# Will this change to a Trainium2 kernel pass its check?

The kernel runs 3 model parts in a row (tinystar, lstm, stablelm) on the 8 cores of one Trainium2 chip. It is written with Tile and Bass and kept as a source tree under src/, which a build step joins into one file. The check builds it, runs it in the instruction-level simulator with the race detector on, and compares the outputs with a reference. The source before the change passes.

## The change

~~~diff
--- a/src/common/norm.py
+++ b/src/common/norm.py
@@ -1,17 +1,25 @@
 from contextlib import nullcontext
 from src.common import moves
-from src.common.types import Act, Alu
+from src.common.types import BF16, Act, Alu
+STATS = 6
+def features(t):
+    n = 2 * (t.shape[-1] - STATS)
+    wide = t.bitcast(BF16)
+    return wide[:, 0:n] if len(t.shape) == 2 else wide[:, :, 0:n]
+def beside(t):
+    n = t.shape[-1] - STATS
+    return t[:, n:] if len(t.shape) == 2 else t[:, :, n:]
 def stats(s, chunks, p, eps):
     for i, x in enumerate(chunks):
         s.dve.mark(s.lanes.nc.vector.bn_stats(p.st[:, i, :], x))
-    finish_stats(s, p, eps)
-def finish_stats(s, p, eps):
+    finish_stats(s, p, eps, p.st)
+def finish_stats(s, p, eps, t, view=None):
     nc = s.lanes.nc
     s.dve.wait_self()
-    s.dve.mark(nc.vector.bn_aggr(p.mv[:], p.st[:]))
+    s.dve.mark(nc.vector.bn_aggr(p.mv[:], t[:] if view is None else view))
     s.dve.wait_self()
     s.dve.mark(nc.vector.tensor_scalar(p.rstd[:], p.mv[:, 1:2], eps, None, Alu.add))
-    s.hand(s.dve, p.rstd, p.st, p.mv)
+    s.hand(s.dve, p.rstd, t, p.mv)
 def power(lanes, c, p, send=None):
     with lanes.tc.issue_after(send.ins) if send is not None else nullcontext():
         lanes.nc.gpsimd.tensor_tensor(p.rstd[:], p.rstd[:], c.minus_half[:], Alu.pow)
--- a/src/duet.py
+++ b/src/duet.py
@@ -35,13 +35,16 @@
             for n in steps:
                 project.rows(s, self.arena, self.c, self.ls, n, 7, s.act)
         return piece
+    def rows_beside(self, s):
+        project.rows(s, self.arena, self.c, self.ls, 1, 7, s.dve)
     def first_rows(self, n):
         def piece(s):
-            project.rows(s, self.arena, self.c, self.ls, n, 7, s.dve)
+            if n == 0:
+                project.rows(s, self.arena, self.c, self.ls, n, 7, s.dve)
             project.first_rows(s, self.arena, self.ls, n, 6)
         return piece
-    def statistics(self, s):
-        heads.statistics(s, self.sl)
+    def turned(self, s):
+        heads.turned(s, self.arena, self.c, self.sl)
     def own_columns(self, s):
         load.own_input(s, self.c, self.sl, self.own)
     def qkv(self, part):
@@ -74,19 +77,19 @@
             (self.second_drive, self.pump(3), self.drive(1, low), self.turn(6)),
             (self.drive(1, high), self.own_inputs, self.columns, self.pump(2), self.first_rows(0), self.drive(2, low), self.turn(2), self.decode.prepare),
             (self.first_rows(1), self.pump(2, behind=True), self.drive(2, high), self.turn(4)),
-            (self.statistics, self.drive(3, low + high)),
-            (self.own_columns, self.pump(2), self.qkv(0), self.qkv(1), self.rotate),
-            (self.pump(4), self.queries, self.own_rows(2, 3), self.scores(0), self.rows(0)),
-            (self.pump(4), self.own_rows(4, 5), self.scores(1), self.scores(2), self.rows(1), self.weigh(0), self.weigh(1), self.rows(2), self.spread(0), self.spread(1)),
-            (self.scores(3), self.rows(3), self.weigh(2), self.weigh(3), self.qkv(2), self.mixed(0), self.mixed(1), self.spread(2),
-             self.taken(0), self.finished(0), self.spread(3), self.own_rows(6), self.mixed(2), self.mixed(3)),
+            (self.turned, self.qkv(0), self.qkv(1), self.rotate),
+            (self.own_columns, self.pump(4), self.queries, self.drive(3, low + high), self.scores(0), self.rows(0), self.own_rows(2)),
+            (self.pump(4), self.scores(1), self.scores(2), self.rows(1), self.weigh(0), self.weigh(1), self.rows(2), self.spread(0), self.spread(1),
+             self.own_rows(3)),
+            (self.pump(2), self.scores(3), self.rows(3), self.weigh(2), self.weigh(3), self.mixed(0), self.spread(2), self.spread(3), self.own_rows(4)),
+            (self.qkv(2), self.mixed(1), self.taken(0), self.finished(0), self.own_rows(5, 6), self.mixed(2), self.mixed(3)),
         )
     def sends(self):
         ls, sl, out = self.ls, self.sl, self.outputs
-        first = lambda cores, *rows: [lambda: self.exchange.to_first(*(out.rows(ls, i) for i in rows), kept=[out.tokens(ls, *cores)])]
-        steps = [first((0, 1)), first((2, 3)), [lambda: self.exchange.gather(sl.x[:], ls.first[:])], first((4,)), first((5,), 0), first((6,)),
-                 first((7,), 1) + [lambda: out.store_rows(0)]]
-        return steps + [[out.store_tokens, lambda: out.store_rows(1)]]
+        first = lambda n, *rows: [lambda: self.exchange.to_first(*(out.rows(ls, i) for i in rows), kept=[out.tokens(ls, n)])]
+        store = lambda *ns: [lambda: out.store_tokens(*ns)]
+        return (first(0), first(1), [lambda: self.exchange.gather(sl.x[:], ls.first[:])], first(2) + store(0, 1), first(3), first(4, 0) + store(2, 3),
+                first(5) + [lambda: out.store_rows(0)], store(4, 5))
     def run(self, outputs):
         self.outputs = outputs
         lanes, arena, c, ls, sl = self.lanes, self.arena, self.c, self.ls, self.sl
@@ -97,11 +100,13 @@
             load.small(s, self.ins, sl, self.vectors)
             self.keys.turn(s, 6)
         for n, (pieces, sends) in enumerate(zip(self.pieces(), self.sends())):
-            steps.run(lanes, arena, c, ls, n, self.exchange, pieces, sends)
-            if n == 3:
+            steps.run(lanes, arena, c, ls, n, self.exchange, pieces, sends, self.rows_beside if n == 2 else None)
+            if n == 2:
+                with Section(lanes, "statistics") as s:
+                    heads.statistics(s, sl)
                 norm.power(lanes, c, sl, self.exchange.cc.last_trigger)
                 with Section(lanes, "centre") as s:
-                    heads.turned(s, arena, c, sl)
+                    heads.centre(s, sl)
         with Section(lanes, "mix") as s:
             self.taken(1)(s)
             self.finished(1)(s)
@@ -110,11 +115,11 @@
             self.exchange.gather(sl.mixall[half][:].rearrange("p r u b -> p r (u b)"), sl.mixt[half][:].rearrange("p u b -> p (u b)"))
         output.run(lanes, arena, sl, 0)
         output.run(lanes, arena, sl, 1)
-        rows = [outputs.rows(ls, i) for i in (2, 3)]
+        rows = [outputs.rows(ls, i) for i in (1, 2, 3)]
         last = [(sl.y2all[half][part], sl.y2[half][part], lambda r, half=half, part=part: sl.y2all[half][part, r, :], range(8))
                 for half, part in enumerate((slice(0, 64), slice(64, 128)))]
-        self.exchange.to_first(rows[0], last[0], rows[1], last[1], settle=ls.y0[:])
-        for i in (2, 3):
+        self.exchange.to_first(*rows, *last, settle=ls.y0[:])
+        for i in (1, 2, 3):
             outputs.store_rows(i)
         for half in range(2):
             outputs.store_last(sl.y2all[half], half)
--- a/src/lstm/plan.py
+++ b/src/lstm/plan.py
@@ -1,4 +1,5 @@
 from src.common.types import BF16, F32, P
+from src.common.norm import STATS
 from src.lstm.config import AHEAD, FT, HID, KT, PER, SEQS, STEPS
 class Plan:
     def inputs(self, n, k):
@@ -31,5 +32,5 @@
         self.h0 = [keys.take(f"ls_h0{i}", [SEQS, HID // 2], BF16) for i in range(2)]
         late = arena.region("ring", skip=62 * 1024)
         self.c0 = late.take("ls_c0", [SEQS, P], BF16)
-        self.first = late.take("ls_first", [P, P], BF16)
+        self.first = late.take("ls_first", [P, P // 2 + STATS], F32)
 
--- a/src/lstm/project.py
+++ b/src/lstm/project.py
@@ -1,5 +1,6 @@
 import concourse.bass as bass
 from src.common import moves
+from src.common.norm import beside, features
 from src.common.types import P
 from src.lstm.config import AHEAD, FT, KT, PER, SEQS
 FIRST = (slice(0, SEQS), slice(SEQS, P))
@@ -31,7 +32,10 @@
     ps = arena.bank(bank)[part, 0:P]
     s.claim(s.pe, bank, ("rows", n))
     n = s.pe.mark(nc.tensor.matmul(ps, lhsT=p.natural[:, 0:part.stop - part.start], rhs=p.y1[0][:, n, :], start=True, stop=True))
-    s.give(bank, s.dve, moves.copy_after(s, s.dve, p.first[part, :], ps, (s.pe, n)))
+    out = p.first[part, :]
+    s.give(bank, s.dve, moves.copy_after(s, s.dve, features(out), ps, (s.pe, n)))
+    s.dve.wait_self()
+    s.dve.mark(nc.vector.bn_stats(beside(out), features(out)))
     s.hand(s.pe, p.y1[0])
     s.done(s.pe, p.natural, arena.pairs[bank // 2])
     s.hand(s.dve, p.first)
--- a/src/lstm/steps.py
+++ b/src/lstm/steps.py
@@ -1,29 +1,31 @@
 from src.common.order import Section
 from src.common.warm import warm
 from src.lstm import cell
-def run(lanes, arena, c, p, n, exchange, pieces, after):
+from src.lstm.config import OUT
+def run(lanes, arena, c, p, n, exchange, pieces, after, beside=None):
     i, t = divmod(n, 2)
     with Section(lanes, f"step{n}") as s:
         s.early(s.pe, arena.pairs[i % 2])
         s.early(s.act, p.gate, p.prod, arena.pairs[i % 2])
         s.early(s.dve, p.gate, p.prod, *p.cell, p.send[t])
+        state = p.state[n - 1] if n else p.h0t
         if n == 0:
             for q in cell.ORDER:
-                cell.back(s, arena, p, 0, 0, q, p.h0t)
+                cell.back(s, arena, p, 0, 0, q, state)
             warm(s, arena, 4, c.ident[:], p.w_back[:, 0, :], 8)
             s.done(s.pe, c.ident)
-            def add(q):
+        def add(q):
+            if q == OUT and beside:
+                beside(s)
+            if n == 0:
                 cell.drive(s, arena, c, p, 0, (q,), (0,))
                 return s.pe.n
-            state = p.h0t
-        else:
-            state = p.state[n - 1]
-            add = lambda q: s.pe.mark(cell.back(s, arena, p, i, t, q, state))
+            return s.pe.mark(cell.back(s, arena, p, i, t, q, state))
         cell.advance(s, arena, p, i, t, add)
         s.give(p.w_back.name, s.pe)
-        s.done(s.pe, p.w_back, arena.pairs[i % 2])
-        s.done(s.pe, state)
+        s.done(s.pe, p.w_back, state, arena.pairs[i % 2])
         s.sp.wait(s.dve, s.dve.n)
+        lanes.nc.sync.nop()
         for piece in pieces:
             piece(s)
     exchange.gather(p.state[n][:], p.send[t][:])
--- a/src/outputs.py
+++ b/src/outputs.py
@@ -1,20 +1,24 @@
 from src.common.types import BF16, P
 from src.lstm.config import SEQS, STEPS
 from src.tinystar.config import D
+TOKENS = ((0, 1), (2, 3), (4,), (5,), (6,), (7,))
 class Outputs:
     def __init__(self, nc, outs, pid):
         self.nc, self.outs, self.pid = nc, outs, pid
-        self.y0 = nc.dram_tensor("y0all", [P, 8, D], BF16)
+        self.y0 = {cores: nc.dram_tensor(f"y0all{cores[0]}", [P, len(cores), D], BF16) for cores in TOKENS}
         self.y1 = [nc.dram_tensor(f"y1all{i}", [SEQS, 2, 8 * P], BF16) for i in range(STEPS // 2)]
     def buffers(self):
-        return [self.y0[:, :, :], *(t[:, :, :] for t in self.y1)]
-    def tokens(self, ls, *cores):
-        return self.y0[:, cores[0]:cores[-1] + 1, :], ls.y0[:], lambda r: self.y0[:, r, :], cores
+        return [t[:, :, :] for t in (*self.y0.values(), *self.y1)]
+    def tokens(self, ls, n):
+        cores = TOKENS[n]
+        return self.y0[cores][:, :, :], ls.y0[:], lambda r: self.y0[cores][:, r - cores[0], :], cores
     def rows(self, ls, i):
         return self.y1[i][:, :, :], ls.y1[i][:], lambda r: self.y1[i][:, :, r * P:(r + 1) * P], range(8)
-    def store_tokens(self):
-        self.nc.sync.dma_start(out=self.outs[0].rearrange("(i c) d -> i c d", c=8), in_=self.y0[:, :, :], max_dma_last_dim=512,
-                               cond=self.pid < 1)
+    def store_tokens(self, *ns):
+        for n in ns:
+            cores = TOKENS[n]
+            rows = self.outs[0].rearrange("(i c) d -> i c d", c=8)[:, cores[0]:cores[-1] + 1, :]
+            self.nc.sync.dma_start(out=rows, in_=self.y0[cores][:, :, :], max_dma_last_dim=512, cond=self.pid < 1)
     def store_rows(self, i):
         for t in range(2):
             first = (2 * i + t) * SEQS
--- a/src/schedule.py
+++ b/src/schedule.py
@@ -33,7 +33,7 @@
         for load in loads:
             load.over(slots[slot])
     return [*first, *second[:3], w_back, w_in, h0a, h0b, b_in, w_own, *second[3:], c0, *values[:2], *keys[:12], *w_q, *keys[12:15], *w_v, *w_k,
-            keys[15], *values[2:12], *w_o, *values[12:]]
+            keys[15], *values[2:8], *values[10:12], *w_o, *values[8:10], *values[12:]]
 def run(tc, ins, outs):
     nc = tc.nc
     arena, lanes = Arena(nc), Lanes(tc, DMAS)
--- a/src/stablelm/heads.py
+++ b/src/stablelm/heads.py
@@ -4,17 +4,17 @@
 TURNED = (range(0, 5), range(5, 8))
 def twice(h):
     return (*TURNED[h], *(8 + k for k in TURNED[h]))
-def halves(p):
-    x = p.x[:].rearrange("b r n -> b (r n)")
-    return [x[:, h * 512:(h + 1) * 512] for h in range(2)]
 def statistics(s, p):
-    norm.stats(s, halves(p), p, EPS)
-    s.hand(s.dve, p.x)
+    norm.finish_stats(s, p, EPS, p.x, norm.beside(p.x[:]))
+def centre(s, p):
+    out, x = p.xn[:].rearrange("p (r n) -> p r n", n=P), norm.features(p.x[:])
+    for h in range(2):
+        norm.centre(s, out[:, 4 * h:4 * h + 4], x[:, 4 * h:4 * h + 4], p)
+    s.done(s.dve, p.mv, p.rstd, p.xn, p.x)
 def turned(s, arena, c, p):
-    ready = [norm.centre(s, p.xn[:, h * 512:(h + 1) * 512], x, p) for h, x in enumerate(halves(p))]
-    s.done(s.dve, p.mv, p.rstd, p.xn, p.x)
     for h, lane in enumerate((s.dve, s.act)):
-        n = norm.turn(s, c, 6 + h, arena.bank16(6 + h), [p.xn[:, k * P:(k + 1) * P] for k in TURNED[h]], max(ready))
+        s.claim(s.pe, 6 + h)
+        n = moves.turn(s, c, arena.bank16(6 + h), [p.xn[:, k * P:(k + 1) * P] for k in TURNED[h]])
         lane.wait(s.pe, n)
         scaled(s, lane, arena, p, h)
     s.done(s.pe, p.xn, c.ident, arena.pairs[3])
--- a/src/stablelm/load.py
+++ b/src/stablelm/load.py
@@ -1,4 +1,5 @@
 import concourse.bass as bass
+from src.common import norm
 from src.common.stream import Load, split
 from src.common.types import P, Alu
 from src.stablelm.config import CHUNK, E, GROUPS, KT, OWN, PER
@@ -38,6 +39,6 @@
     halves = (slice(0, KT // 2), slice(KT // 2, KT))
     return [[Load(t, *split(t[:, ks], view(name, ks), 4)) for ks in halves] for t, name in zip((*p.w, p.w_o), "qkvo")]
 def own_input(s, c, p, lane):
-    src = p.x[:].rearrange("b (q r) n -> b q (r n)", r=2)[:, bass.ds(c.pid % 4, 1), :]
-    s.load(lane, p.xown[:], src.rearrange("b q n -> b (q n)"), p.xown, p.x)
+    src = norm.features(p.x[:]).rearrange("b (q r) n -> b q r n", r=2)[:, bass.ds(c.pid % 4, 1)]
+    s.load(lane, p.xown[:].rearrange("b (r n) -> b r n", r=2), src.rearrange("b q r n -> b (q r) n"), p.xown, p.x)
 
--- a/src/stablelm/plan.py
+++ b/src/stablelm/plan.py
@@ -1,4 +1,5 @@
 from src.common.types import BF16, F32, P
+from src.common.norm import STATS
 from src.stablelm.config import BATCH, CHUNK, GROUPS, HALF, HEADS, KT, OWN, PER, ROT, RUN
 KB = 1024
 VALUES = (("ring", 45 * KB), ("ring", 18 * KB), ("ring", 27 * KB), ("ring", 36 * KB), ("raw", 0), ("ring", 0), ("keys", 0), ("keys", 8 * KB))
@@ -22,9 +23,8 @@
         places = [(name, skip + at) for name, skip in VALUES for at in (0, 4 * KB)]
         self.values = [arena.region(name, skip=skip).take(f"sl_v{i}", [P, CHUNK, RUN], BF16) for i, (name, skip) in enumerate(places)]
         early = arena.region("act")
-        self.x = early.take("sl_x", [P, 8, P], BF16)
+        self.x = early.take("sl_x", [P, 8, P // 2 + STATS], F32)
         self.xown = early.take("sl_xown", [P, OWN], BF16)
-        self.st = early.take("sl_st", [P, 2, 6], F32)
         self.mv = early.take("sl_mv", [P, 2], F32)
         self.rstd = early.take("sl_rstd", [P, 1], F32)
         self.stat = early.take("sl_stat", [P, 8, GROUPS], F32)
--- a/src/tinystar/ffn.py
+++ b/src/tinystar/ffn.py
@@ -43,7 +43,7 @@
     awake(4)
     s.pe.wait(s.dve, s.dve.n)
     awake(2)
-    norm.finish_stats(s, p, EPS)
+    norm.finish_stats(s, p, EPS, p.st)
     s.pe.wait(s.dve, s.dve.n)
     awake(2)
 def up(s, arena, p, l, weights, side, counts):
~~~

## Review

The change replaces sl_x by a tile that carries statistics beside the features, moves pieces among the steps and splits y0all. First question: how does src/duet.py order the pieces before the change?

~~~text
$ cat -n src/duet.py | sed -n '1,80p'
1	from src.common import norm
2	from src.common.order import Section
3	from src.common.types import Act
4	from src.common.warm import warm
5	from src.lstm import cell, project, start, steps
6	from src.stablelm import attend, heads, load, output
7	class Duet:
8	    def __init__(self, lanes, arena, c, ls, sl, keys, stream, exchange, ins, vectors):
9	        self.lanes, self.arena, self.c, self.ls, self.sl, self.stream, self.exchange = lanes, arena, c, ls, sl, stream, exchange
10	        self.keys, self.decode = keys, attend.Decode(lanes.nc, arena, c, sl)
11	        self.own, self.vectors, self.ins = lanes.dma(), vectors, ins
12	    def turn(self, n):
13	        return lambda s: self.keys.turn(s, n)
14	    def pump(self, n, behind=False):
15	        def piece(s):
16	            if behind:
17	                s.sp.wait(s.dve, s.dve.n)
18	            self.stream.pump(s, n)
19	        return piece
20	    def drive(self, i, quarters, step=(0, 1)):
21	        return lambda s: cell.drive(s, self.arena, self.c, self.ls, i, quarters, step)
22	    def second_drive(self, s):
23	        self.drive(0, range(4), (1,))(s)
24	    def columns(self, s):
25	        load.columns(s, self.arena, self.c, self.sl, 4)
26	    def warm(self, n):
27	        def piece(s):
28	            warm(s, self.arena, 5, self.c.ident[:], self.ls.w_back[:, 0, :], n)
29	            s.done(s.pe, self.c.ident)
30	        return piece
31	    def own_inputs(self, s):
32	        project.own_columns(s, self.c, self.ls, s.dve)
33	    def own_rows(self, *steps):
34	        def piece(s):
35	            for n in steps:
36	                project.rows(s, self.arena, self.c, self.ls, n, 7, s.act)
37	        return piece
38	    def first_rows(self, n):
39	        def piece(s):
40	            project.rows(s, self.arena, self.c, self.ls, n, 7, s.dve)
41	            project.first_rows(s, self.arena, self.ls, n, 6)
42	        return piece
43	    def statistics(self, s):
44	        heads.statistics(s, self.sl)
45	    def own_columns(self, s):
46	        load.own_input(s, self.c, self.sl, self.own)
47	    def qkv(self, part):
48	        return lambda s: heads.project(s, self.arena, self.c, self.sl, part)
49	    def rotate(self, s):
50	        heads.rotate(s, self.sl)
51	    def queries(self, s):
52	        heads.spread(s, self.arena, self.c, self.sl, self.decode)
53	    def scores(self, g):
54	        return lambda s: self.decode.scores(s, g)
55	    def rows(self, *groups):
56	        return lambda s: self.decode.rows(s, *groups)
57	    def weigh(self, g):
58	        return lambda s: self.decode.weigh(s, g)
59	    def spread(self, g):
60	        return lambda s: self.decode.spread(s, g)
61	    def mixed(self, g):
62	        return lambda s: self.decode.mix(s, g)
63	    def taken(self, half):
64	        def piece(s):
65	            self.decode.take(s, 2 * half)
66	            self.decode.take(s, 2 * half + 1)
67	            self.decode.new_weights(s, half)
68	        return piece
69	    def finished(self, half):
70	        return lambda s: self.decode.finish(s, half)
71	    def pieces(self):
72	        low, high = (0, 1), (2, 3)
73	        return (
74	            (self.second_drive, self.pump(3), self.drive(1, low), self.turn(6)),
75	            (self.drive(1, high), self.own_inputs, self.columns, self.pump(2), self.first_rows(0), self.drive(2, low), self.turn(2), self.decode.prepare),
76	            (self.first_rows(1), self.pump(2, behind=True), self.drive(2, high), self.turn(4)),
77	            (self.statistics, self.drive(3, low + high)),
78	            (self.own_columns, self.pump(2), self.qkv(0), self.qkv(1), self.rotate),
79	            (self.pump(4), self.queries, self.own_rows(2, 3), self.scores(0), self.rows(0)),
80	            (self.pump(4), self.own_rows(4, 5), self.scores(1), self.scores(2), self.rows(1), self.weigh(0), self.weigh(1), self.rows(2), self.spread(0), self.spread(1)),
~~~

Lines 71 to 80 show the lists of pieces, with statistics in step 3 before the change. The rows of rows_beside now run inside step 2 ahead of the OUT quarter. How does Section in src/common/order.py treat done, hand, early, claim and give?

~~~text
$ cat -n src/common/order.py | sed -n '1,80p'
1	class Lane:
2	    def __init__(self, engine, sem):
3	        self.engine, self.sem, self.n, self.seen = engine, sem, 0, {}
4	    def mark(self, inst, by=1):
5	        inst.then_inc(self.sem, by)
6	        self.n += by
7	        return self.n
8	    def wait(self, other, n):
9	        if n > self.seen.get(other, 0):
10	            self.engine.wait_ge(other.sem, n)
11	            self.seen[other] = n
12	    def wait_self(self):
13	        self.wait(self, self.n)
14	class Lanes:
15	    def __init__(self, tc, dmas):
16	        nc = tc.nc
17	        self.tc, self.nc = tc, nc
18	        self.spare = [tc.alloc_semaphore(f"dma{i}") for i in range(dmas)]
19	        self.pe = Lane(nc.tensor, tc.alloc_semaphore("lane_pe"))
20	        self.act = Lane(nc.scalar, tc.alloc_semaphore("lane_act"))
21	        self.dve = Lane(nc.vector, tc.alloc_semaphore("lane_dve"))
22	        self.pool = Lane(nc.gpsimd, tc.alloc_semaphore("lane_pool"))
23	        self.sp = Lane(nc.sync, None)
24	        self.dmas = []
25	    def dma(self):
26	        lane = Lane(None, self.spare.pop(0))
27	        self.dmas.append(lane)
28	        return lane
29	class Section:
30	    def __init__(self, lanes, name):
31	        self.lanes, self.name, self.keys, self.credits, self.arrivals = lanes, name, {}, {}, {}
32	        self.ends, self.hands, self.banks = {}, [], {}
33	        self.pe, self.act, self.dve, self.pool, self.sp = lanes.pe, lanes.act, lanes.dve, lanes.pool, lanes.sp
34	    def _all(self):
35	        return [self.pe, self.act, self.dve, self.pool, self.sp, *self.lanes.dmas]
36	    def __enter__(self):
37	        for lane in self._all():
38	            lane.n, lane.seen = 0, {}
39	        self.guard = self.lanes.tc.tile_critical(name=self.name, done=self.keys)
40	        self.guard.__enter__()
41	        return self
42	    def done(self, lane, *tensors):
43	        self.banks.update({(lane, t.name): (lane.n, t) for t in tensors if t.name.startswith("banks")})
44	        self.ends.setdefault(lane, {}).update((t.name, t) for t in tensors if not t.name.startswith("banks"))
45	    def hand(self, lane, *tensors, skip=0):
46	        self.hands.append((lane, lane.n + skip, tensors))
47	    def alone(self, c, lane, *tensors):
48	        self.hand(lane, *tensors)
49	        lane.mark(lane.engine.copy(c.spark[:], c.minus_half[:]) if lane is self.act else lane.engine.engine_nop())
50	    def early(self, lane, *tensors):
51	        lane.engine.clobber_nop([lane.engine.lower_ap(t[:]) for t in tensors])
52	    def give(self, what, lane, n=None):
53	        self.credits.setdefault(what, []).append((lane, lane.n if n is None else n))
54	    def claim(self, lane, *what):
55	        for one in what:
56	            for other, n in self.credits.pop(one, ()):
57	                lane.wait(other, n)
58	    def arrived(self, lane, tensor):
59	        for dma, n in self.arrivals.get(tensor.name, ()):
60	            lane.wait(dma, n)
61	    def load(self, lane, out, in_, *tensors, engine=None, run=None):
62	        cap = {"max_dma_last_dim": run} if run else {}
63	        n = lane.mark((engine or self.lanes.nc.sync).dma_start(out=out, in_=in_, **cap), 16)
64	        if tensors:
65	            self.done(lane, *tensors)
66	        return n
67	    def __exit__(self, *args):
68	        if args[0] is None:
69	            for (lane, _), (n, bank) in self.banks.items():
70	                self.keys.setdefault((lane.sem, n), []).append(bank[:])
71	            for lane, n, tensors in self.hands:
72	                self.keys.setdefault((lane.sem, min(n, lane.n)), []).extend(t[:] for t in tensors)
73	            for lane in self._all():
74	                if lane.n:
75	                    self.keys.setdefault((lane.sem, lane.n), []).extend(t[:] for t in self.ends.get(lane, {}).values())
76	        return self.guard.__exit__(*args)
~~~

What does the cell do in src/lstm/cell.py: which waits, banks and order of quarters meet the new rows_beside piece?

~~~text
$ cat -n src/lstm/cell.py | sed -n '1,80p'
1	from src.common.types import P, Act, Alu
2	from src.lstm.config import CELL, FORGET, FT, IN, KT, OUT, SEQS
3	ORDER = (FORGET, IN, CELL, OUT)
4	def gate(arena, i, t, q):
5	    bank = t if q in (FORGET, CELL) else 1 - t
6	    return arena.bank(2 * (i % 2) + bank)[:, q * SEQS:(q + 1) * SEQS]
7	def fold(s, p):
8	    both = p.w_in[:, 0:2, :]
9	    s.dve.mark(s.lanes.nc.vector.tensor_tensor(both, both, p.w_in[:, FT:KT, :], Alu.add))
10	    s.hand(s.dve, p.w_in)
11	def drive(s, arena, c, p, i, quarters, steps=(0, 1)):
12	    nc = s.lanes.nc
13	    s.claim(s.pe, ("gates", i % 2))
14	    for q in quarters:
15	        for t in steps:
16	            out = gate(arena, i, t, q)
17	            for k in range(FT):
18	                nc.tensor.matmul(out, lhsT=p.w_in[:, k, q * P:(q + 1) * P], rhs=p.inputs(2 * i + t, k), start=i > 0 and q == IN and k == 0, stop=False,
19	                                 skip_group_check=True)
20	            last = nc.tensor.matmul(out, lhsT=p.b_in[:, q * P:(q + 1) * P], rhs=c.ones[:, 0:SEQS], start=False, stop=False, skip_group_check=True)
21	    s.pe.mark(last)
22	    s.done(s.pe, p.w_in, p.b_in, *(p.xt[min(2 * i + t, 1)] for t in steps), c.ones, arena.pairs[i % 2])
23	def back(s, arena, p, i, t, q, state):
24	    for k in range(KT):
25	        last = s.lanes.nc.tensor.matmul(gate(arena, i, t, q), lhsT=p.w_back[:, k, q * P:(q + 1) * P], rhs=state[:, k, :],
26	                                        start=i + t == 0 and q in (FORGET, IN) and k == 0, stop=k == KT - 1, skip_group_check=True)
27	    return last
28	def advance(s, arena, p, i, t, add):
29	    nc = s.lanes.nc
30	    old, new = p.cell[t], p.cell[1 - t]
31	    over = {CELL: FORGET, OUT: IN}
32	    read = {}
33	    for q in ORDER:
34	        if q in over:
35	            s.pe.wait(s.act, read[over[q]])
36	        s.act.wait(s.pe, add(q))
37	        read[q] = s.act.mark(nc.scalar.activation(p.gate[:, q, :], gate(arena, i, t, q), Act.Tanh, scale=1.0 if q == CELL else 0.5))
38	        if q == FORGET:
39	            s.dve.wait(s.act, read[q])
40	            s.dve.mark(nc.vector.scalar_tensor_tensor(p.prod[:, 1, :], p.gate[:, q, :], 1.0, old[:], Alu.add, Alu.mult))
41	        if q == CELL:
42	            s.dve.wait(s.act, read[q])
43	            s.dve.mark(nc.vector.scalar_tensor_tensor(p.prod[:, 0, :], p.gate[:, IN, :], 1.0, p.gate[:, q, :], Alu.add, Alu.mult))
44	            s.dve.wait_self()
45	            summed = s.dve.mark(nc.vector.tensor_tensor(p.prod[:, 1, :], p.prod[:, 0, :], p.prod[:, 1, :], Alu.add))
46	    s.give(("gates", i % 2), s.act)
47	    s.done(s.act, arena.pairs[i % 2])
48	    s.act.wait(s.dve, summed)
49	    n = s.act.mark(nc.scalar.activation(p.prod[:, 0, :], p.prod[:, 1, :], Act.Tanh, scale=0.5))
50	    s.dve.wait(s.act, read[OUT])
51	    s.dve.mark(nc.vector.tensor_scalar(p.gate[:, OUT, :], p.gate[:, OUT, :], 0.5, 0.5, Alu.mult, Alu.add))
52	    s.dve.wait_self()
53	    s.dve.mark(nc.vector.tensor_scalar(new[:], p.prod[:, 1, :], 0.5, None, Alu.mult))
54	    s.dve.wait(s.act, n)
55	    s.hand(s.act, p.gate, p.prod)
56	    s.dve.mark(nc.vector.tensor_tensor(p.send[t][:], p.gate[:, OUT, :], p.prod[:, 0, :], Alu.mult))
57	    s.hand(s.dve, p.send[t])
58	    s.hand(s.dve, p.gate, p.prod, *p.cell, skip=1)
~~~

cell.py line 3 shows OUT last, and the rows stand on the tensor engine ahead of it. Hazard named: drive(3) after pump(4) may read overwritten inputs. What order and placement does src/schedule.py give?

~~~text
$ cat -n src/schedule.py | sed -n '1,75p'
1	from src.common.arena import Arena
2	from src.common.consts import Consts
3	from src.common.exchange import Exchange
4	from src.common.order import Lanes
5	from src.common.stream import RING, Stream, split
6	from src.duet import Duet
7	from src.outputs import Outputs
8	from src.lstm import load as lstm_load
9	from src.lstm import start as lstm_start
10	from src.lstm.config import STEPS
11	from src.lstm.plan import Plan as LstmPlan
12	from src.stablelm import load as stablelm_load
13	from src.stablelm.keys import Keys
14	from src.stablelm.plan import Plan as StablelmPlan
15	from src.tinystar import layers as tinystar
16	from src.tinystar import load as tinystar_load
17	from src.tinystar.plan import Plan as TinystarPlan
18	SENDS = 2 + 2 * 2 + 2 + STEPS + 6 + 1 + STEPS // 2 + 2 + 2 + 1
19	DMAS = RING + 5
20	def all_loads(ins, c, ts, ls, sl):
21	    first, second = tinystar_load.loads(ins, ts, 0), tinystar_load.loads(ins, ts, 1)
22	    keys = stablelm_load.cache(sl.raw, ins["stablelm_k_past"], lambda out, src: split(out, src, 4))
23	    values = stablelm_load.cache(sl.values, ins["stablelm_v_past"], lambda out, src: split(out, src, 4))
24	    w_q, w_k, w_v, w_o = stablelm_load.weights(ins, sl)
25	    slots = ts.slots.tensors
26	    for i, load in enumerate(values[12:]):
27	        load.over(sl.keys[i])
28	    for i, slot in ((0, 5), (2, 2), (4, 3), (6, 4)):
29	        for load in values[i:i + 2]:
30	            load.over(slots[slot])
31	    w_back, w_in, h0a, h0b, c0, b_in, w_own = lstm_load.loads(ins, c, ls)
32	    for slot, loads in ((0, w_q), (1, w_k), (6, (c0, *w_v))):
33	        for load in loads:
34	            load.over(slots[slot])
35	    return [*first, *second[:3], w_back, w_in, h0a, h0b, b_in, w_own, *second[3:], c0, *values[:2], *keys[:12], *w_q, *keys[12:15], *w_v, *w_k,
36	            keys[15], *values[2:12], *w_o, *values[12:]]
37	def run(tc, ins, outs):
38	    nc = tc.nc
39	    arena, lanes = Arena(nc), Lanes(tc, DMAS)
40	    ts, ls, sl = TinystarPlan(arena), LstmPlan(arena), StablelmPlan(arena)
41	    stream = Stream(lanes)
42	    def first(s, c):
43	        tinystar_load.first(s, ins, c, ts, lanes.dma())
44	    c = Consts(lanes, arena, first, (*ts.rows, ls.b_in, sl.bias))
45	    outputs = Outputs(nc, outs, c.pid)
46	    stream.add(all_loads(ins, c, ts, ls, sl))
47	    keys, vectors = Keys(sl), [lanes.dma() for _ in range(2)]
48	    buffers = [*(t[:] for t in (*ts.kvall, *ts.htx, ts.partx, *ls.xt, *ls.state, sl.x, *sl.mixall, *sl.y2all)), *outputs.buffers()]
49	    with Exchange(tc, SENDS, buffers) as exchange:
50	        hand_over = lambda s, ready: lstm_start.turned(s, arena, c, ls, ready)
51	        tinystar.run(lanes, arena, c, ts, stream, exchange, ins, vectors, ls.y0, hand_over, keys)
52	        Duet(lanes, arena, c, ls, sl, keys, stream, exchange, ins, vectors[0]).run(outputs)
~~~

Where does the lstm plan place w_in, xt, xown, the state tiles, c0 and first?

~~~text
$ cat -n src/lstm/plan.py | sed -n '1,40p'
1	from src.common.types import BF16, F32, P
2	from src.lstm.config import AHEAD, FT, HID, KT, PER, SEQS, STEPS
3	class Plan:
4	    def inputs(self, n, k):
5	        src = self.xt[0] if n == 0 else self.xt[1]
6	        return src[:].rearrange("p r (n f b) -> p n f r b", f=FT, b=PER)[:, max(n - 1, 0), k]
7	    def __init__(self, arena):
8	        early = arena.region("act", skip=3072)
9	        self.xt = [early.take(f"ls_xt{i}", [P, 8, n * FT * PER], BF16) for i, n in enumerate(AHEAD)]
10	        act = arena.region("act", skip=12 * 1024)
11	        self.state = [act.take(f"ls_state{i}", [P, KT, SEQS], BF16) for i in range(STEPS)]
12	        h0t = act.at
13	        self.h0t = act.take("ls_h0t", [P, KT, SEQS], BF16)
14	        self.xown = arena.place("ls_xown", [P, STEPS, SEQS], BF16, h0t)
15	        act = arena.region("act", skip=36 * 1024)
16	        self.send = [act.take(f"ls_send{i}", [P, SEQS], BF16) for i in range(2)]
17	        self.cell = [act.take(f"ls_cell{i}", [P, SEQS], F32) for i in range(2)]
18	        self.gate = act.take("ls_gate", [P, 4, SEQS], F32)
19	        self.prod = act.take("ls_prod", [P, 2, SEQS], F32)
20	        self.xsend = act.take("ls_xsend", [P, STEPS, FT, PER], BF16)
21	        self.y1 = [act.take(f"ls_y1{i}", [SEQS, 2, P], BF16) for i in range(4)]
22	        self.y0 = arena.region("act", skip=46080).take("y0", [P, FT * P], BF16)
23	        const = arena.region("const", skip=11 * 1024)
24	        self.w_own = const.take("ls_w_own", [P, KT, P], BF16)
25	        self.b_in = const.take("ls_b_in", [P, 5 * P], BF16)
26	        self.natural = const.take("ls_natural", [SEQS, SEQS], BF16)
27	        raw = arena.region("raw")
28	        self.w_in = raw.take("ls_w_in", [P, KT, 4 * P], BF16)
29	        self.w_back = raw.take("ls_w_back", [P, KT, 4 * P], BF16)
30	        keys = arena.region("keys", skip=60 * 1024 + P)
31	        self.h0 = [keys.take(f"ls_h0{i}", [SEQS, HID // 2], BF16) for i in range(2)]
32	        late = arena.region("ring", skip=62 * 1024)
33	        self.c0 = late.take("ls_c0", [SEQS, P], BF16)
34	        self.first = late.take("ls_first", [P, P], BF16)
~~~

Where does the stablelm plan place x, the weights, the values and the other tiles of the act region?

~~~text
$ cat -n src/stablelm/plan.py | sed -n '1,75p'
1	from src.common.types import BF16, F32, P
2	from src.stablelm.config import BATCH, CHUNK, GROUPS, HALF, HEADS, KT, OWN, PER, ROT, RUN
3	KB = 1024
4	VALUES = (("ring", 45 * KB), ("ring", 18 * KB), ("ring", 27 * KB), ("ring", 36 * KB), ("raw", 0), ("ring", 0), ("keys", 0), ("keys", 8 * KB))
5	class Plan:
6	    def __init__(self, arena):
7	        const = arena.region("const", skip=14 * KB + 512)
8	        self.rows = const.take("sl_rows", [2 * KT, P], BF16)
9	        self.vec = const.take("sl_vec", [P, 2 * KT], F32)
10	        self.bias = const.take("sl_bias", [P, 3 * OWN], BF16)
11	        self.cs16 = const.take("sl_cs16", [P, 4, ROT], BF16)
12	        self.cs = const.take("sl_cs", [P, 4, ROT], F32)
13	        self.stack = const.take("sl_stack", [P, OWN // HEADS], BF16)
14	        self.place = const.take("sl_place", [P, PER], F32)
15	        self.quarter = const.take("sl_quarter", [P, GROUPS], F32)
16	        self.w = [arena.region("ring", skip=skip * KB).take(f"sl_w{n}", [P, KT, OWN], BF16) for n, skip in (("q", 0), ("k", 9), ("v", 54))]
17	        self.w_o = arena.region("ring", skip=9 * KB).take("sl_w_o", [P, KT, OWN], BF16)
18	        keys = arena.region("keys")
19	        self.keys = [keys.take(f"sl_k{i}", [P, CHUNK, P, 2], BF16) for i in range(BATCH // CHUNK)]
20	        keys = arena.region("keys", skip=P)
21	        self.raw = [keys.take(f"sl_raw{i}", [P, CHUNK, RUN], BF16) for i in range(BATCH // CHUNK)]
22	        places = [(name, skip + at) for name, skip in VALUES for at in (0, 4 * KB)]
23	        self.values = [arena.region(name, skip=skip).take(f"sl_v{i}", [P, CHUNK, RUN], BF16) for i, (name, skip) in enumerate(places)]
24	        early = arena.region("act")
25	        self.x = early.take("sl_x", [P, 8, P], BF16)
26	        self.xown = early.take("sl_xown", [P, OWN], BF16)
27	        self.st = early.take("sl_st", [P, 2, 6], F32)
28	        self.mv = early.take("sl_mv", [P, 2], F32)
29	        self.rstd = early.take("sl_rstd", [P, 1], F32)
30	        self.stat = early.take("sl_stat", [P, 8, GROUPS], F32)
31	        self.ht = arena.region("act", skip=26112).take("sl_ht", [P, KT, P], BF16)
32	        early = arena.region("act", skip=26112 + 4 * KB)
33	        self.qkv = early.take("sl_qkv", [P, 3 * OWN], F32)
34	        self.rot = early.take("sl_rot", [P, 2, 8 * 2 * ROT], F32)
35	        self.qd = early.take("sl_qd", [P, OWN], BF16)
36	        self.qx = early.take("sl_qx", [P, 2, HEADS, BATCH], BF16)
37	        assert early.at <= arena.region("act", skip=36 * KB).at
38	        late = arena.region("act", skip=8 * KB)
39	        self.y2all = [late.take(f"sl_y2all{i}", [P, 8, OWN], BF16) for i in range(2)]
40	        self.xn = arena.region("act", skip=43904).take("sl_xn", [P, HALF], BF16)
41	        dead = arena.region("const", skip=2 * KB)
42	        self.scores = dead.take("sl_scores", [P, GROUPS, P], F32)
43	        self.back = dead.take("sl_back", [P, GROUPS, P], BF16)
44	        self.weights = dead.take("sl_weights", [P, GROUPS, P], BF16)
45	        self.px = [dead.take(f"sl_px{g}", [P, 2, 8, PER], BF16) for g in range(GROUPS)]
46	        self.conv = dead.take("sl_conv", [P, 2, P], F32)
47	        assert dead.at <= arena.region("const", skip=11 * KB).at
48	        late = arena.region("act", skip=16 * KB)
49	        self.m1 = late.take("sl_m1", [P, HEADS, P], BF16)
50	        self.mix32 = late.take("sl_mix32", [P, OWN], F32)
51	        self.mixb = late.take("sl_mixb", [P, OWN], BF16)
52	        self.mixt = [late.take(f"sl_mixt{i}", [P, 2, P // 2], BF16) for i in range(2)]
53	        self.y2 = [late.take(f"sl_y2{i}", [P, OWN], BF16) for i in range(2)]
54	        late = arena.region("act", skip=3 * KB)
55	        self.mixall = [late.take(f"sl_mixall{i}", [P, 8, 2, P // 2], BF16) for i in range(2)]
~~~

Schedule lines 35 to 36 put values[8:12] before w_o; plan lines 4 and 22 place value 8 at raw 0, the place of ls_w_in (lstm plan line 28), and value 9 at raw 4 KB. What do the decode pieces in src/stablelm/attend.py claim, give and read?

~~~text
$ cat -n src/stablelm/attend.py | sed -n '1,80p'
1	from src.common import moves
2	from src.common.types import P, Act, Alu, Axis
3	from src.stablelm.config import CHUNK, E, HEADS, OWN, PARTS, PER, SCALE
4	from src.stablelm.heads import regroup
5	SCORES = MIX = (4, 5, 0, 1)
6	class Decode:
7	    def __init__(self, nc, arena, c, p):
8	        self.nc, self.arena, self.c, self.p = nc, arena, c, p
9	        self.counts = {}
10	    def note(self, s, lane, *key):
11	        self.counts.setdefault((s, *key), []).append((lane, lane.n))
12	    def follow(self, s, lane, *key):
13	        for other, n in self.counts.get((s, *key), ()):
14	            lane.wait(other, n)
15	    def prepare(self, s):
16	        for t in (self.p.qx, *self.p.px):
17	            s.dve.mark(self.nc.vector.memset(t[:], 0.0))
18	        s.done(s.dve, self.p.qx, *self.p.px)
19	    def scores(self, s, g):
20	        nc, p, bank = self.nc, self.p, SCORES[g]
21	        s.claim(s.pe, bank)
22	        ps = self.arena.bank(bank)[:, 0:P].rearrange("p (h b) -> p h b", b=PER)
23	        for keys in p.keys[PARTS * g:PARTS * (g + 1)]:
24	            s.claim(s.pe, ("turned", keys.name))
25	        self.follow(s, s.pe, "queries")
26	        for b in range(g * PER, (g + 1) * PER):
27	            keys = p.keys[b // CHUNK]
28	            for t in range(2):
29	                last = nc.tensor.matmul(ps[:, :, b % PER], lhsT=keys[:, b % CHUNK, :, t], rhs=p.qx[:, t, :, b], start=b % PER + t == 0,
30	                                        stop=b % PER + t == PER, skip_group_check=True)
31	        s.pe.mark(last)
32	        self.note(s, s.pe, "scored", g)
33	        for keys in p.keys[PARTS * g:PARTS * (g + 1)]:
34	            s.give(keys.name, s.pe)
35	        s.done(s.pe, p.qx, self.arena.pairs[bank // 2], *p.keys[PARTS * g:PARTS * (g + 1)])
36	    def turned_scores(self, g):
37	        return self.arena.bank(SCORES[g])[:, P:2 * P]
38	    def rows(self, s, *groups):
39	        p, counts = self.p, []
40	        for g in groups:
41	            self.follow(s, s.act, "scored", g)
42	            counts.append(moves.copy(s, s.act, p.scores[:, g, :], self.arena.bank(SCORES[g])[:, 0:P]))
43	            s.done(s.act, p.scores, self.arena.pairs[SCORES[g] // 2])
44	        for g, n in zip(groups, counts):
45	            s.pe.wait(s.act, n)
46	            s.pe.mark(self.nc.tensor.transpose(self.turned_scores(g), p.scores[:, g, :], self.c.ident32[:]))
47	            self.note(s, s.pe, "rows", g)
48	            s.done(s.pe, p.scores, self.arena.pairs[SCORES[g] // 2], self.c.ident32)
49	    def weigh(self, s, g):
50	        nc, p, pair = self.nc, self.p, self.arena.pairs[SCORES[g] // 2]
51	        col = lambda i: p.stat[:, i, g:g + 1]
52	        self.follow(s, s.dve, "rows", g)
53	        s.dve.mark(nc.vector.reduce_max(col(1), self.turned_scores(g), axis=Axis.X))
54	        s.dve.wait_self()
55	        n = s.dve.mark(nc.vector.tensor_scalar(col(1), col(1), col(0), -SCALE, Alu.max, Alu.mult))
56	        s.act.wait(s.dve, n)
57	        s.act.mark(nc.scalar.activation(p.weights[:, g, :], self.turned_scores(g), Act.Exp, bias=col(1), scale=SCALE, accum_out=col(3)))
58	        s.act.mark(nc.scalar.activation(col(2), col(0), Act.Exp, bias=col(1), scale=SCALE))
59	        s.give(SCORES[g], s.act)
60	        self.note(s, s.act, "weighed", g)
61	        s.done(s.dve, p.stat, pair)
62	        s.done(s.act, p.stat, p.weights, pair)
63	    def spread(self, s, g):
64	        nc, p = self.nc, self.p
65	        col = lambda i: p.stat[:, i, g:g + 1]
66	        self.follow(s, s.dve, "weighed", g)
67	        s.dve.mark(nc.vector.tensor_tensor(col(4), col(3), col(2), Alu.add))
68	        s.dve.wait_self()
69	        s.dve.mark(nc.vector.reciprocal(col(4), col(4)))
70	        s.dve.wait_self()
71	        s.dve.mark(nc.vector.tensor_scalar(p.weights[:, g, :], p.weights[:, g, :], col(4), None, Alu.mult))
72	        s.dve.mark(nc.vector.tensor_tensor(col(5), col(2), col(4), Alu.mult))
73	        s.dve.wait_self()
74	        s.dve.mark(nc.vector.transpose(p.back[:, g, :], p.weights[:, g, :]))
75	        s.dve.wait_self()
76	        src = p.back[:, g, :].rearrange("p (r s b) -> p r s b", r=2, s=2)
77	        out = p.px[g][:].rearrange("p r (h s) b -> p h r s b", s=2)
78	        s.act.wait(s.dve, s.dve.n)
79	        for h in range(HEADS):
80	            rows = slice(h * PER, (h + 1) * PER)
~~~

Attend line 5 maps scores(2) to bank 0; the diff puts it in step 5, whose gates are in banks 0 and 1 by cell line 6, and claim finds no credit for 0. cell lines 31 to 35 wait per bank. Do docs judge PSUM races by bank or by bytes?

~~~text
$ grep -rnE '[Bb]ank.*(race|conflict|granul|same|concurr|collision)|(race|conflict|granul|collision).*[Bb]ank' docs
(library or docs, not printed)
~~~

What are the integer constants of the quarters in src/lstm/config.py, which give the columns of each gate?

~~~text
$ grep -rnE = src/lstm/config.py
1:STEPS, SEQS, HID = 8, 96, 1024
2:KT = HID // 128
3:FT = 6
4:FIRST_I, PER = 32, 12
5:IN, FORGET, CELL, OUT = range(4)
6:AHEAD = (1, STEPS - 1)
~~~

docs memories/02-psum.md line 206 says that the detector judges two engines by bank and quadrant, whatever the bytes; attend.py printed no wait on the gates in scores. Is that rule about order or about simulated time?

~~~text
$ cat -n docs/trainium-docs/memories/02-psum.md | sed -n '181,212p'
(library or docs, not printed)
~~~

Does Tile insert waits between instructions inside tile_critical, or is the body left to the author's semaphores?

~~~text
$ grep -rnE tile_critical docs/trainium-docs/programming-models
(library or docs, not printed)
~~~

Which credits and claims over the whole of src name a bank number or the gates, so that a credit for bank 0 in step 5 can be found or excluded?

~~~text
$ grep -rnE '\.(give|claim)\(' src
src/tinystar/project.py:47:        s.claim(s.pe, bank)
src/tinystar/project.py:58:            s.give(bank, lane)
src/tinystar/project.py:78:        s.claim(s.pe, 5)
src/tinystar/attend.py:37:        self.claim(bank, *([bank + 1] if m > 1 else []))
src/tinystar/attend.py:58:        self.claim(3)
src/tinystar/attend.py:70:        self.claim(bank)
src/tinystar/attend.py:91:            self.claim(bank)
src/tinystar/attend.py:112:        self.claim(3)
src/tinystar/attend.py:158:                    a.claim(bank)
src/tinystar/load.py:39:    s.give(bank, s.dve, s.dve.mark(nc.vector.tensor_copy(p.vec[l][:, B_KV:B_KV + 1], ps[:, HEADS:n])))
src/common/norm.py:21:    s.claim(s.pe, bank)
src/common/warm.py:2:    s.claim(s.pe, bank)
src/common/stream.py:17:            s.give(t.name, s.pe)
src/common/stream.py:40:            s.claim(s.sp, *load.names)
src/lstm/project.py:13:    s.give(p.xown.name, lane)
src/lstm/project.py:18:    s.claim(s.pe, bank, p.xown.name)
src/lstm/project.py:25:    s.give(bank, lane, k)
src/lstm/project.py:26:    s.give(("rows", n), lane, k)
src/lstm/project.py:32:    s.claim(s.pe, bank, ("rows", n))
src/lstm/project.py:34:    s.give(bank, s.dve, moves.copy_after(s, s.dve, p.first[part, :], ps, (s.pe, n)))
src/lstm/cell.py:13:    s.claim(s.pe, ("gates", i % 2))
src/lstm/cell.py:46:    s.give(("gates", i % 2), s.act)
src/lstm/steps.py:23:        s.give(p.w_back.name, s.pe)
src/stablelm/attend.py:21:        s.claim(s.pe, bank)
src/stablelm/attend.py:24:            s.claim(s.pe, ("turned", keys.name))
src/stablelm/attend.py:34:            s.give(keys.name, s.pe)
src/stablelm/attend.py:59:        s.give(SCORES[g], s.act)
src/stablelm/attend.py:87:        s.claim(s.pe, bank)
src/stablelm/attend.py:107:            s.give(MIX[g], lane)
src/stablelm/attend.py:114:        s.claim(s.pe, 6)
src/stablelm/attend.py:115:        s.give(6, s.dve, regroup(s, self.p, self.arena.bank(6), self.p.stat[:, 5, :], self.p.stat[:, 6, :], half, rows))
src/stablelm/attend.py:121:        s.claim(s.pe, 2 + half)
src/stablelm/attend.py:129:        s.claim(s.dve, "qkv")
src/stablelm/attend.py:136:        s.claim(s.pe, 7)
src/stablelm/attend.py:140:        s.give(7, s.dve, moves.copy_after(s, s.dve, p.mixt[half][:].rearrange("p u b -> p (u b)"), out, (s.pe, n)))
src/stablelm/heads.py:26:    s.give(6 + h, lane)
src/stablelm/heads.py:27:    s.give(("ht", h), lane)
src/stablelm/heads.py:32:    s.claim(s.pe, bank)
src/stablelm/heads.py:35:        s.claim(s.pe, ("ht", h))
src/stablelm/heads.py:39:    s.give(p.w[n].name, s.pe, k)
(48 lines in all)
~~~

Docs showed that Tile adds no waits between the instructions of a tile_critical body and that unordered accesses by two engines to one bank and quadrant count as a conflict even at other bytes. The grep printed 40 of the 48 give and claim lines; the credit after the gates bears the name ("gates", i % 2) (cell.py:46), and the credit that weigh gives for SCORES[g] (attend.py:59) comes after scores(2) in step 5. Does the check report the bank 0 conflict of step 5?

## Verdict

1. The change moves scores(2) from step 6 to step 5. attend.py line 5 gives it bank 0. In step 5, i=2 and t=1, so cell.py line 6 puts IN and OUT in bank 0.
2. Before, step 6 used banks 2 and 3 for gates, and the section boundary ordered bank 0 (cell.py line 47). In step 5 the own rows also preceded scores.
3. Now the tensor engine issues back(OUT), scores(1), scores(2). cell.py line 46 credits ("gates", 0), but attend.py line 21 claims 0, which has no credit in this section. The queries and turned keys belong to earlier sections. PE has waited for the FORGET and IN reads (cell.py line 35), not for a later one, so the ACT read of OUT (line 37) is unordered with the PE write. Columns 288 to 383 and 0 to 127 differ, yet the detector judges by bank and quadrant. This hazard should fire.
4. drive(3) stands in step 4. If the 17 last loads are left to the duet (likely, earlier pumps were not counted), values 8 and 9 over w_in load in step 5, so this closes.

Forecast: data race.

## The check

~~~text
tile_stack_tinystar_lstm_stablelm.py: 35 modules, 1737 lines
E   concourse.bass_interp.WorkerRaceCondition: Worker process crashed during simulation: 1 (exit code 1), 2 (exit code 1), 3 (exit code 1), 4 (exit code 1), 6 (exit code 1), 7 (exit code 1), 8 (exit code 1)
E   Worker 1 raised bass_rust.PsumBankConflict: PSUM bank conflict (core 0): PE WRITE(banks01) and the earlier Activation READ(banks01) both use PSUM bank 0, partitions 0-31, and nothing orders them: the earlier instruction is Activation instruction #203 and engine PE is only synchronized with Activation instructions through #201. Two engines may not access one 2048-byte PSUM bank within the same 32-partition quadrant at the same time, reads included and whether or not their bytes overlap (here partitions 0-127 on Activation and 0-127 on PE): the bank is one single-ported RAM per partition and the hardware does not arbitrate. On trn2 the NEFF runs to completion and NRT reports TRAINIUM_NC_ERROR_TYPE_PSUM_COLLISION (NRT_EXEC_COMPLETED_WITH_ERR, code 1004), a colliding read can return corrupted data and a colliding Activation or DVE write is mostly dropped; measured for every pairing of a PE write, an Activation read or write and a DVE read or write in one block, clean across quadrants and across banks. Order the two with a semaphore wait, or put them on different banks. (neuron-cc's s
E   Prior Instruction I-3954 : ACT Activation wait:S[lane_pe]>=250 out=[dt.float32@timed_kernel/ls_gate_160_set+288:[[384, 128], [1, 96]]] in=[dt.float32@banks01_set+288:[[1024, 128], [1, 96]], 0, 0.5, 0] func=ActivationFunctionType.Tanh  update:S[lane_act]++1 layer=timed_kernel
E   Current Instruction I-4037 :  PE Matmult wait:S[dma1]>=224 out=[dt.float32@banks01_set:[[1024, 128], [32, 4]]] in=[dt.bfloat16@timed_kernel/sl_qx_246_set+64:[[1024, 128], [128, 4]], dt.bfloat16@timed_kernel/sl_k8_197_set:[[2048, 128], [2, 128]]] start_tensor_calc=True stop_tensor_calc=False tile_size=(128, 128) tile_position=(0, 0)  layer=timed_kernel
E   Prior READ AP: PhysicalAccessPattern(ap=[[1024, 128], [1, 96]], offset=288, dtype=dt.float32, dynamic_ap_info=None, memref='banks01', memsetref='banks01_set', shape_register=None, bass_ap=None)
E   Current WRITE AP: PhysicalAccessPattern(ap=[[1024, 128], [32, 4]], offset=0, dtype=dt.float32, dynamic_ap_info=None, memref='banks01', memsetref='banks01_set', shape_register=None, bass_ap=None)
E   Prior Instruction Traceback:
E     File "test_sim_stack_tinystar_lstm_stablelm.py", line 1161, in test_tile_stack_tinystar_lstm_stablelm
E       _rtest()
E     File "test_sim_stack_tinystar_lstm_stablelm.py", line 867, in test_tile_stack_tinystar_lstm_stablelm
E       _ret = tile_stack_tinystar_lstm_stablelm_kernel(tc, ins, outs)
E     File "src/main.py:10, in tile_stack_tinystar_lstm_stablelm_kernel
E       schedule__run(tc, ins, outs)
E     File "src/schedule.py:52, in schedule__run
E       duet__Duet(lanes, arena, c, ls, sl, keys, stream, exchange, ins, vectors[0]).run(outputs)
E     File "src/duet.py:103, in run
E       lstm_steps__run(lanes, arena, c, ls, n, self.exchange, pieces, sends, self.rows_beside if n == 2 else None)
E     File "src/lstm/steps.py:24, in lstm_steps__run
E       lstm_cell__advance(s, arena, p, i, t, add)
E     File "src/lstm/cell.py:37, in lstm_cell__advance
E       read[q] = s.act.mark(nc.scalar.activation(p.gate[:, q, :], lstm_cell__gate(arena, i, t, q), common_types__Act.Tanh, scale=1.0 if q == lstm_config__CELL else 0.5))
E   Current Instruction Traceback:
E     File "test_sim_stack_tinystar_lstm_stablelm.py", line 1161, in test_tile_stack_tinystar_lstm_stablelm
E       _rtest()
E     File "test_sim_stack_tinystar_lstm_stablelm.py", line 867, in test_tile_stack_tinystar_lstm_stablelm
E       _ret = tile_stack_tinystar_lstm_stablelm_kernel(tc, ins, outs)
E     File "src/main.py:10, in tile_stack_tinystar_lstm_stablelm_kernel
E       schedule__run(tc, ins, outs)
E     File "src/schedule.py:52, in schedule__run
E       duet__Duet(lanes, arena, c, ls, sl, keys, stream, exchange, ins, vectors[0]).run(outputs)
E     File "src/duet.py:103, in run
E       lstm_steps__run(lanes, arena, c, ls, n, self.exchange, pieces, sends, self.rows_beside if n == 2 else None)
E     File "src/lstm/steps.py:30, in lstm_steps__run
E       piece(s)
E     File "src/duet.py:57, in <lambda>
E       return lambda s: self.decode.scores(s, g)
E     File "src/stablelm/attend.py:29, in scores
E       last = nc.tensor.matmul(ps[:, :, b % stablelm_config__PER], lhsT=keys[:, b % stablelm_config__CHUNK, :, t], rhs=p.qx[:, t, :, b], start=b % stablelm_config__PER + t == 0,
E   (The other workers' errors are in this exception's `raised`, and on stderr.)
1 failed
~~~

## Finding the cause

The check reports the bank 0 conflict of step 5, with cell.py line 37 as the read and attend.py line 29 as the write. The credit ("gates", 0) given at cell.py line 46 exists and lacks a claimant. Does the kernel pass if Decode.scores claims the gates credit of its pair of banks?

The message names a PE write to banks01, partitions 0-31, unordered with the earlier Activation read #203 of columns 288 to 383; PE is synchronized with Activation through #201 alone. The read is the Tanh of the OUT gate in step 5 (cell.py line 37, i=2, t=1, bank 0). The write is the first matmul of scores(2), bank 0 by attend.py line 5. The tensor engine waits for the IN read at cell.py line 35, then issues OUT, scores(1) and scores(2). Line 46 of cell.py leaves the credit ("gates", 0), but attend.py line 21 claims the bank number alone. The changed list in src/duet.py set it off: scores(2) moved from step 6, whose gates use banks 2 and 3, to step 5, and own_rows no longer stands ahead of it.

~~~diff
--- a/src/stablelm/attend.py
+++ b/src/stablelm/attend.py
@@ -18,7 +18,7 @@
         s.done(s.dve, self.p.qx, *self.p.px)
     def scores(self, s, g):
         nc, p, bank = self.nc, self.p, SCORES[g]
-        s.claim(s.pe, bank)
+        s.claim(s.pe, bank, ("gates", bank // 2))
         ps = self.arena.bank(bank)[:, 0:P].rearrange("p (h b) -> p h b", b=PER)
         for keys in p.keys[PARTS * g:PARTS * (g + 1)]:
             s.claim(s.pe, ("turned", keys.name))
~~~

In step 5 the tensor engine waits for the Activation read of the OUT gate before scores(2), so the bank 0 conflict should go away. That read depends on earlier work alone, so no cycle arises. The kernel likely passes; the strided bn_aggr view remains the less certain point.

~~~text
tile_stack_tinystar_lstm_stablelm.py: 35 modules, 1737 lines
Relative error of output 0 in the simulator: 4.566e-03
Relative error of output 1 in the simulator: 4.888e-03
Relative error of output 2 in the simulator: 5.971e-03
1 passed
~~~

## Why

The changed lists in src/duet.py run scores(2) in step 5, where src/lstm/cell.py (lines 5 and 6) puts the OUT gate in bank 0, also the bank of scores(2) in src/stablelm/attend.py. The Tanh read of that gate was Activation instruction #203; the tensor engine was synchronized only through #201 when attend.py line 29 wrote other columns. The check raised PsumBankConflict, which docs/trainium-docs/memories/02-psum.md gives for unordered accesses of two engines to one bank and quadrant, whatever their bytes. With one edit, by which scores also claims the credit ("gates", bank // 2) left at cell.py line 46, the check passed.

To carry away: scores(2) on bank 0 held in step 6, whose gates lie in banks 2 and 3, and in step 5 with the gates credit claimed; it failed in step 5 without that claim.

Read before the verdict: src/duet.py:1-80, src/common/order.py:1-80, src/lstm/cell.py:1-80, src/schedule.py:1-75, src/lstm/plan.py:1-40, src/stablelm/plan.py:1-75, src/stablelm/attend.py:1-80, docs/trainium-docs/memories/02-psum.md:181-212.
